# Will this change to a Trainium2 kernel pass its check?

The kernel runs 3 model parts in a row (electra, cnx2, lstm) on the 8 cores of one Trainium2 chip. It is written with Tile and Bass and kept as a source tree under src/, which a build step joins into one file. The check builds it, runs it in the instruction-level simulator with the race detector on, and compares the outputs with a reference. The source before the change passes.

## The change

~~~diff
--- a/src/cnx2/output.py
+++ b/src/cnx2/output.py
@@ -1,10 +1,12 @@
+from src.common.order import after
 from src.common.types import BF16, P
 from src.cnx2.config import CT, D, T
 TILES = T // P
 def rows(k, i):
-    x, y, ps = k.sb("l_xT"), k.sb(f"c_y{i % 2}"), k.ps(6 + i % 2, [P, D], BF16, "y1")
+    x, y, ps = k.sb("l_xT"), k.sb(f"c_y{i}"), k.ps(6 + i % 2, [P, D], BF16, "y1")
     for t in range(CT):
         k.nc.tensor.transpose(ps[:, t * P : (t + 1) * P], x[:, t, i * P : (i + 1) * P], k.sb("ident")[:, :])
     k.nc.scalar.copy(y[:], ps[:])
-    k.nc.sync.dma_start(out=k.outs[1][i * P : (i + 1) * P, :], in_=y[:])
+def store(k, i, gate):
+    after(k, k.nc.sync.dma_start(out=k.outs[1][i * P : (i + 1) * P, :], in_=k.sb(f"c_y{i}")[:]), gate, "between exchanges")
 
--- a/src/cnx2/plan.py
+++ b/src/cnx2/plan.py
@@ -35,7 +35,7 @@
 SPANS = [
     Span("c_mask", (P, WIDE), F32, "begin", "c0_sum"),
     Span("c_yT", (P, CT, OWN), BF16, "c1_sum", "l_recur"),
-    *[Span(f"c_y{i}", (P, D), BF16, "l_recur", "l_recur") for i in range(2)],
+    *[Span(f"c_y{i}", (P, D), BF16, "l_recur", "l_recur") for i in range(T // P)],
     *block_spans(0),
     *block_spans(1),
 ]
--- a/src/electra/attention.py
+++ b/src/electra/attention.py
@@ -49,7 +49,8 @@
         if i + 1 < NT:
             normalize(k, i + 1)
         if i:
-            spin(k, 6 + i % 2, 1)
+            if i + 1 < NT:
+                spin(k, 6 + i % 2, 1)
             mix(k, i - 1)
     windows(k)
 
--- a/src/electra/qkv.py
+++ b/src/electra/qkv.py
@@ -16,7 +16,7 @@
         c = slice(h * HALF, (h + 1) * HALF)
         pairs = [(w[:, t, :], xT[:, t, c]) for t in range(KT)] + [(row[:, : 2 * E], ones[:1, :HALF])]
         group(k, qk[:, h, :HALF], pairs)
-        spin(k, 7, 2)
+        spin(k, 7, 4)
         nc.vector.tensor_single_scalar(k.sb("e_qT")[:, c], qk[:E, h, :HALF], SCALE, ALU.mult)
         nc.scalar.activation(k.sb("e_kT")[:, c], qk[E:, h, :HALF], ACT.Copy)
 def values(k):
--- a/src/lstm/plan.py
+++ b/src/lstm/plan.py
@@ -29,10 +29,10 @@
     *[Span(f"l_wback{r}_raw", (P, GATES, HS), BF16, *RAW[2 + r // 6]) for r in range(KR)],
     *[Span(f"l_win{t}", (P, CH, GATES, CU), BF16, RAW[t // 6][1], "l_recur") for t in range(KT)],
     *[Span(f"l_wback{r}", (P, CH, GATES, CU), BF16, RAW[2 + r // 6][1], "l_recur") for r in range(KR)],
-    Span("l_bin_raw", (1, GATES, HS), BF16, "c1_down", "l_begin"),
+    Span("l_bin_raw", (1, GATES, HS), BF16, "c0_conv", "l_begin"),
     Span("l_bin", (1, CH, GATES, CU), BF16, "l_begin", "l_recur"),
-    Span("l_h0", (B, H), BF16, "c1_down", "l_begin"),
-    Span("l_c0", (P, HS), BF16, "c1_down", "l_begin"),
+    Span("l_h0", (B, H), BF16, "c0_conv", "l_begin"),
+    Span("l_c0", (P, HS), BF16, "c0_conv", "l_begin"),
     Span("l_off", (P, 1), F32, "c0_conv", "c1_up"),
     Span("l_iota", (P, CT, HS), F32, "c0_up", "c1_up"),
     Span("l_sel", (P, CT, HS), BF16, "c1_up", "l_out"),
@@ -44,8 +44,8 @@
     *[Span(f"l_t{i}", (P, 3, CU), F32, "l_begin", "l_recur") for i in range(2)],
     *[Span(f"l_hb{i}", (P, CU), BF16, "l_begin", "l_recur") for i in range(2)],
     *[Span(f"l_hs{i}", (CU, P), BF16, "l_begin", "l_recur") for i in range(2)],
-    Span("l_wo", (P, KR, HS), BF16, "c1_down", "l_out"),
-    Span("l_brow", (1, HS + H), BF16, "c1_down", "l_out"),
+    Span("l_wo", (P, KR, HS), BF16, "c0_down", "l_out"),
+    Span("l_brow", (1, HS + H), BF16, "c0_conv", "l_out"),
     *[Span(f"l_wmup{t}", (P, 3, FS), BF16, "c0_conv", "l_out") for t in range(HT // 3)],
     *[Span(f"l_wmdown{m}", (P, H), BF16, "c0_down", "l_out") for m in range(FM)],
     Span("l_pick", (ROWS, Q), BF16, "begin", "l_out"),
--- a/src/lstm/recur.py
+++ b/src/lstm/recur.py
@@ -1,18 +1,21 @@
+from src.common.warm import spin
 from src.lstm.cell import update
 from src.lstm.config import B, CH, CU, STEPS
 from src.lstm.gates import Gates
+REST = 4
 AHEAD = 6
 def first_gates(k):
     got = k.sb("l_xg")
     gates = Gates(k, 0, lambda t: got[:, 0, t, :B])
     gates.state(stop=False)
     return gates
-def run(k, now, between):
+def run(k, now, arrived, between):
     h, x = k.sb("l_h"), k.sb("l_xT")
     for step in range(STEPS):
         slot = h[:, step + 1].rearrange("p (a j) b -> p a (j b)", j=CH)
         with k.exchange.open(slot, stream="state") as port:
             now.state() if step else now.inputs(stop=True)
+            arrived(step)
             then = None
             if step + 1 < STEPS:
                 rows = slice((step + 1) * B, (step + 2) * B)
@@ -23,4 +26,5 @@
                 then.inputs()
             now = then
         between(step)
+        spin(k, 7, REST)
 
--- a/src/lstm/tail.py
+++ b/src/lstm/tail.py
@@ -11,49 +11,50 @@
     def turn(self, c):
         with norm.open_turn(self.k, c) as port:
             norm.turn(self.k, c, port)
+    def arrived(self, step):
+        if 0 < step <= c_output.TILES:
+            c_output.store(self.k, step - 1, self.k.stream.gate())
     def between(self, step):
         k = self.k
         if step < c_output.TILES:
             c_output.rows(k, step)
-        if step == 3:
+        elif step == 3:
             self.open_proj(0)
         elif step == 4:
             self.close_proj(0)
         elif step == 5:
             norm.normalize(k, 0)
+            self.open_proj(1)
         elif step == 6:
             self.turn(0)
         elif step == 7:
             mlp.up(k, 0, (0, 1))
         elif step == 8:
             mlp.up(k, 0, (2,))
-            self.open_proj(1)
+            self.close_proj(1)
         elif step == 9:
-            self.close_proj(1)
-            mlp.partial(k, 0, (0,))
+            norm.normalize(k, 1)
+            mlp.partial(k, 0)
         elif step == 10:
-            norm.normalize(k, 1)
-            mlp.partial(k, 0, (1, 2))
             with mlp.open_down(k, 0) as port:
                 mlp.scatter(k, 0, port)
+            self.turn(1)
+            self.open_proj(2)
         elif step == 11:
-            self.open_proj(2)
-            norm.turned(k, 1)
+            mlp.up(k, 1)
     def rest(self):
         k = self.k
-        with norm.open_turn(k, 1) as port:
-            norm.gather(k, 1, port)
-        output.rows(k, 0)
         self.close_proj(2)
         with norm.open_turn(k, 2) as port:
-            mlp.up(k, 1)
+            mlp.partial(k, 1)
+            spin(k, 2, 3)
             norm.normalize(k, 2)
-            mlp.partial(k, 1, (0,))
             norm.turn(k, 2, port)
-        mlp.partial(k, 1, (1, 2))
         with mlp.open_down(k, 1) as port:
             mlp.scatter(k, 1, port)
-        opened, src = output.open_send(k, range(1), "out0", behind=plan.of(k, 2, "nTa")[:1, 0, 0, :1])
+        output.rows(k, 0)
+        output.rows(k, 1)
+        opened, src = output.open_send(k, range(2), "out0", behind=plan.of(k, 2, "nTa")[:1, 0, 0, :1])
         with opened as send:
             send([src])
         with mlp.open_down(k, 2) as port:
@@ -61,13 +62,12 @@
             mlp.partial(k, 2)
             mlp.scatter(k, 2, port)
         output.store(k, 0)
-        output.rows(k, 1)
+        output.store(k, 1)
         banks = output.open_rows(k, 2)
-        opened, src = output.open_send(k, range(1, 3), "out1")
+        opened, src = output.open_send(k, range(2, 3), "out1")
         with opened as send:
-            spin(k, 2, 6)
+            spin(k, 2, 8)
             output.close_rows(k, 2, banks)
             send([src])
-        output.store(k, 1)
         output.store(k, 2)
 
--- a/src/schedule.py
+++ b/src/schedule.py
@@ -50,16 +50,16 @@
     conv.take(k)
 LOADS = {
     "begin": (
-        lambda k, g: [l_plan.load_up(k, g, i) for i in range(4)],
-        lambda k, g: [l_plan.load_offset(k, g), l_plan.load_state(k, g, range(6))],
+        lambda k, g: [l_plan.load_offset(k, g), l_plan.load_small(k, g), *(l_plan.load_up(k, g, i) for i in range(4))],
+        lambda k, g: l_plan.load_state(k, g, range(6)),
     ),
     "up": (
         lambda k, g: l_plan.load_input(k, g, range(6, 12)),
         lambda k, g: l_plan.load_state(k, g, range(6, 12)),
     ),
     "down": (
-        lambda k, g: [l_plan.load_down(k, g, m) for m in range(3)],
-        lambda k, g: [l_plan.load_small(k, g), l_plan.load_proj(k, g)],
+        lambda k, g: [l_plan.load_proj(k, g), *(l_plan.load_down(k, g, m) for m in range(3))],
+        lambda k, g: None,
     ),
 }
 def block(k, b):
@@ -119,7 +119,7 @@
     spin(k, 6, 5)
     begin.take_input(k)
     tail = Tail(k)
-    recur.run(k, gates, tail.between)
+    recur.run(k, gates, tail.arrived, tail.between)
     k.stage("l_out")
     tail.rest()
 def run(k):
~~~

## Review

The diff moves the first stages of l_bin_raw, l_h0, l_c0, l_wo and l_brow in src/lstm/plan.py and moves their loads in src/schedule.py. How does the plan define spans and loads, and which loader writes which tile?

~~~text
$ cat -n src/lstm/plan.py | sed -n '1,80p'
1	import concourse.bass as bass
2	import numpy as np
3	from src.common.arena import Span
4	from src.common.params import Columns
5	from src.common.types import BF16, CORES, F32, P
6	from src.lstm.config import B, CH, CT, CU, FM, FS, GATES, H, HS, HT, IN, KR, KT, PARTS, POS, Q, ROWS, STEPS, T, ZW
7	COLS = Columns("l", dict(b_mup=FM, g_m=HT, b_m=HT), "c0_conv", "l_begin", "l_out")
8	RAW = (("e_ffn", "c0_conv"), ("c0_up", "c0_down"), ("c1_conv", "c1_conv"), ("c1_up", "c1_down"))
9	SETS = 2
10	def part_spans(c):
11	    l = f"l{c}_"
12	    return [
13	        Span(l + "z", (ROWS, ZW), F32, "l_recur", "l_out"),
14	        Span(l + "zr", (Q, CORES, ZW), F32, "l_recur", "l_out"),
15	        Span(l + "mv", (Q, 4), F32, "l_recur", "l_out"),
16	        Span(l + "n", (Q, H), BF16, "l_recur", "l_out"),
17	        Span(l + "nT", (P, HT, Q), BF16, "l_recur", "l_out"),
18	        Span(l + "nTa", (P, CORES, HT, Q), BF16, "l_recur", "l_out"),
19	        Span(l + "hid", (P, FM, ROWS), BF16, "l_recur", "l_out"),
20	        Span(l + "ys", (ROWS, H), BF16, "l_recur", "l_out"),
21	        Span(l + "yr", (ROWS, H), BF16, "l_recur", "l_out"),
22	    ]
23	def stream(c):
24	    return f"rows{c % SETS}"
25	def of(k, c, name):
26	    return k.sb(f"l{c % SETS}_{name}")
27	SPANS = [
28	    *[Span(f"l_win{t}_raw", (P, GATES, HS), BF16, *RAW[t // 6]) for t in range(KT)],
29	    *[Span(f"l_wback{r}_raw", (P, GATES, HS), BF16, *RAW[2 + r // 6]) for r in range(KR)],
30	    *[Span(f"l_win{t}", (P, CH, GATES, CU), BF16, RAW[t // 6][1], "l_recur") for t in range(KT)],
31	    *[Span(f"l_wback{r}", (P, CH, GATES, CU), BF16, RAW[2 + r // 6][1], "l_recur") for r in range(KR)],
32	    Span("l_bin_raw", (1, GATES, HS), BF16, "c1_down", "l_begin"),
33	    Span("l_bin", (1, CH, GATES, CU), BF16, "l_begin", "l_recur"),
34	    Span("l_h0", (B, H), BF16, "c1_down", "l_begin"),
35	    Span("l_c0", (P, HS), BF16, "c1_down", "l_begin"),
36	    Span("l_off", (P, 1), F32, "c0_conv", "c1_up"),
37	    Span("l_iota", (P, CT, HS), F32, "c0_up", "c1_up"),
38	    Span("l_sel", (P, CT, HS), BF16, "c1_up", "l_out"),
39	    Span("l_c", (P, CU), F32, "l_begin", "l_recur"),
40	    Span("l_xg", (P, CORES, CT, POS), BF16, "c1_down", "l_recur"),
41	    Span("l_xT", (P, CT, T), BF16, "l_begin", "l_out"),
42	    Span("l_h", (P, STEPS + 1, KR, B), BF16, "c1_sum", "l_out"),
43	    *[Span(f"l_s{i}", (P, GATES, CU), F32, "l_begin", "l_recur") for i in range(2)],
44	    *[Span(f"l_t{i}", (P, 3, CU), F32, "l_begin", "l_recur") for i in range(2)],
45	    *[Span(f"l_hb{i}", (P, CU), BF16, "l_begin", "l_recur") for i in range(2)],
46	    *[Span(f"l_hs{i}", (CU, P), BF16, "l_begin", "l_recur") for i in range(2)],
47	    Span("l_wo", (P, KR, HS), BF16, "c1_down", "l_out"),
48	    Span("l_brow", (1, HS + H), BF16, "c1_down", "l_out"),
49	    *[Span(f"l_wmup{t}", (P, 3, FS), BF16, "c0_conv", "l_out") for t in range(HT // 3)],
50	    *[Span(f"l_wmdown{m}", (P, H), BF16, "c0_down", "l_out") for m in range(FM)],
51	    Span("l_pick", (ROWS, Q), BF16, "begin", "l_out"),
52	    Span("l_y", (ROWS, PARTS, H), BF16, "begin", "l_out"),
53	    *COLS.spans,
54	    *[s for c in range(SETS) for s in part_spans(c)],
55	]
56	def specs(all8):
57	    return {
58	        "lstm_w_o": (None, all8),
59	        "lstm_b_o": (all8,),
60	        "lstm_w_mup": (None, all8),
61	        "lstm_b_mup": (all8,),
62	        "lstm_w_mdown": (all8, None),
63	    }
64	def load_input(k, gate, tiles):
65	    w = k.ins["lstm_w_in"][:, :].rearrange("(t p) (g n) -> p t g n", p=P, g=GATES)
66	    for t in tiles:
67	        win = k.sb(f"l_win{t}_raw")
68	        k.stream.load(win, [(win[:], w[:, t, :, bass.ds(k.pid * HS, HS)])], gate=gate)
69	def load_state(k, gate, tiles):
70	    w = k.ins["lstm_w_back"][:, :].rearrange("(p r) (g n) -> p r g n", p=P, g=GATES)
71	    for r in tiles:
72	        wback = k.sb(f"l_wback{r}_raw")
73	        k.stream.load(wback, [(wback[:], w[:, r, :, bass.ds(k.pid * HS, HS)])], gate=gate)
74	def load_small(k, gate):
75	    i, ld, mine = k.ins, k.stream.load, bass.ds(k.pid * HS, HS)
76	    b, h0, c0, row = (k.sb("l_" + x) for x in ("bin_raw", "h0", "c0", "brow"))
77	    ld(b, [(b[:], i["lstm_b_in"][:].rearrange("(o g n) -> o g n", o=1, g=GATES)[:, :, mine])], gate=gate)
78	    ld(h0, [(h0[:], i["lstm_h0"][:, :])], gate=gate)
79	    ld(c0, [(c0[B * j : B * (j + 1), :], i["lstm_c0"][:, mine]) for j in range(4)], gate=gate)
80	    vec = lambda name: i[name][:].rearrange("(o n) -> o n", o=1)
~~~

Lines 10-26 give two sets of part tiles, so parts 0 and 2 share tiles and streams, and lines 77-79 load l_bin_raw, l_h0 and l_c0, three of the tiles whose spans move. Following the LOADS hunk: in which stage does each load run, and what gate does it take?

~~~text
$ cat -n src/schedule.py | sed -n '14,93p'
14	    e_plan.load_first(k)
15	    consts.build(k)
16	    begin.pick(k)
17	    e_plan.load_rest(k)
18	    for b in range(2):
19	        c_plan.load_params(k, b)
20	    c_plan.load_mask(k)
21	    attention.prepare(k)
22	    e_plan.load_residual(k)
23	    e_output.clear(k)
24	    spin(k, 7, 7)
25	    k.stage("e_qkv")
26	    qkv.transpose_x(k)
27	    spin(k, 7, 3)
28	    qkv.project(k)
29	    k.stage("e_attn")
30	    with k.exchange.open(k.sb("e_mixT")[:]) as port:
31	        attention.attend(k)
32	        port.scatter(k.sb("e_mix")[:], "R (p a) S c -> S (R p) a c", a=4)
33	    k.nc.scalar.preload_act_table(ACT.Gelu_apprx_tanh)
34	    k.stage("e_proj")
35	    e_plan.COLS.build(k, 6)
36	    ps = proj.open_sums(k)
37	    c_plan.COLS[0].build(k, 7)
38	    spin(k, 5, 12)
39	    proj.project(k, ps)
40	    k.stage("e_ffn")
41	    gate = k.stream.gate()
42	    for b in range(2):
43	        c_plan.load_weights(k, b, gate)
44	    l_plan.load_input(k, gate, range(6))
45	    y = ffn.ffn(k)
46	    taps.build(k, 0)
47	    taps.bias(k, 0)
48	    k.stage("e_out")
49	    ffn.finish(k, y)
50	    conv.take(k)
51	LOADS = {
52	    "begin": (
53	        lambda k, g: [l_plan.load_up(k, g, i) for i in range(4)],
54	        lambda k, g: [l_plan.load_offset(k, g), l_plan.load_state(k, g, range(6))],
55	    ),
56	    "up": (
57	        lambda k, g: l_plan.load_input(k, g, range(6, 12)),
58	        lambda k, g: l_plan.load_state(k, g, range(6, 12)),
59	    ),
60	    "down": (
61	        lambda k, g: [l_plan.load_down(k, g, m) for m in range(3)],
62	        lambda k, g: [l_plan.load_small(k, g), l_plan.load_proj(k, g)],
63	    ),
64	}
65	def block(k, b):
66	    ex, loads = k.exchange.open, {name: lambda g, f=f: f[b](k, g) for name, f in LOADS.items()}
67	    with ex(k.sb(f"c{b}_hTa")[:]) as port:
68	        k.stage(f"c{b}_conv")
69	        loads["begin"](k.stream.gate())
70	        if b == 0:
71	            down.prepare(k)
72	        conv.run(k, b, port)
73	    if b == 0:
74	        c_plan.COLS[1].build(k, 6)
75	        e_output.rows(k)
76	        conv.residual(k)
77	        taps.bias(k, 1)
78	        taps.build(k, 1, range(4))
79	    name = "l_wback" if b else "l_win"
80	    place.place_six(k, name, 0, 3 if b else 4)
81	    spin(k, 7, 11)
82	    with ex(k.sb(f"c{b}_sums")[:]) as port:
83	        k.stage(f"c{b}_up")
84	        up.run(k, b, port, loads["up"])
85	    if b:
86	        begin.select(k)
87	        e_output.store(k)
88	    else:
89	        begin.count(k)
90	    spin(k, 7, 5)
91	    with ex(k.sb(f"c{b}_yr")[:]) as port:
92	        k.stage(f"c{b}_down")
93	        grn.scale(k, b)
~~~

The previous lines left open how placement and streams work. Following the names Span, spin, after and gate from the diff: where are these defined?

~~~text
$ grep -rnE '^\s*def |^class ' src/common
src/common/params.py:3:class Columns:
src/common/params.py:4:    def __init__(self, name, sizes, born, built, dies):
src/common/params.py:15:    def load(self, k, sources, gate=None):
src/common/params.py:19:    def build(self, k, bank):
src/common/params.py:24:    def tile(self, k):
src/common/params.py:26:    def col(self, k, key, i=0):
src/common/params.py:29:    def cols(self, k, key):
src/common/transpose.py:2:def blocks(k, bank, src, rows, width, which, name):
src/common/clear.py:1:def clear(k, slots):
src/common/warm.py:2:def turn_over(k, ps, count):
src/common/warm.py:6:def spin(k, bank, count):
src/common/section.py:2:class Flag:
src/common/section.py:3:    def __init__(self, k, name):
src/common/section.py:5:    def raise_by(self, inst):
src/common/section.py:9:class Section:
src/common/section.py:10:    def __init__(self, k, name):
src/common/section.py:12:    def flag(self, name):
src/common/section.py:20:    def done(self, inst, flag):
src/common/section.py:22:    def wait(self, engine, flag, count):
src/common/section.py:27:    def after(self, inst, flag, count):
src/common/section.py:30:    def finished(self, flag, *tiles):
src/common/section.py:34:def section(k, name):
src/common/arena.py:8:class Span:
src/common/arena.py:15:    def bytes(self):
src/common/arena.py:20:    def meets(self, other):
src/common/arena.py:22:def place(spans):
src/common/arena.py:35:class Arena:
src/common/arena.py:36:    def __init__(self, tc, stack, spans):
src/common/arena.py:44:    def stage(self, name):
src/common/arena.py:47:    def __call__(self, name):
src/common/arena.py:53:    def bank(self, first, shape, dtype, name):
src/common/stream.py:4:class Stream:
src/common/stream.py:5:    def __init__(self, k):
src/common/stream.py:8:    def gate(self, behind=None):
src/common/stream.py:13:    def load(self, tile, pairs, queue="sp", gate=None):
src/common/order.py:3:def after(k, late, early, reason):
src/common/consts.py:14:def build(k):
src/common/matmul.py:2:def group(k, out, pairs, start=True, stop=True):
src/common/matmul.py:7:def turned(k, out, blocks):
src/common/matmul.py:10:def copy(k, out, in_, act):
(66 lines in all)
~~~

Block 0 takes the first lambda of each LOADS pair and block 1 the second (schedule.py:66); the begin loads take a stream gate in stage c0_conv or c1_conv (lines 68-69). Following the grep hit at src/common/arena.py:8-53: how are bytes assigned, and what bounds them?

~~~text
$ cat -n src/common/arena.py | sed -n '1,62p'
1	from dataclasses import dataclass
2	import concourse.bass as bass
3	from src.common.stages import ORDER, STAGES
4	from src.common.types import BANK, size_of
5	ALIGN = 64
6	LIMIT = 207 * 1024
7	@dataclass(frozen=True)
8	class Span:
9	    name: str
10	    shape: tuple
11	    dtype: object
12	    born: str
13	    dies: str
14	    @property
15	    def bytes(self):
16	        n = size_of(self.dtype)
17	        for d in self.shape[1:]:
18	            n *= d
19	        return -(-n // ALIGN) * ALIGN
20	    def meets(self, other):
21	        return ORDER[self.born] <= ORDER[other.dies] and ORDER[other.born] <= ORDER[self.dies]
22	def place(spans):
23	    placed, at = [], {}
24	    for s in sorted(spans, key=lambda s: (-s.bytes, ORDER[s.born], s.name)):
25	        assert s.name not in at, s.name
26	        taken = sorted((at[t.name], at[t.name] + t.bytes) for t in placed if s.meets(t))
27	        off = 0
28	        for lo, hi in taken:
29	            if off + s.bytes <= lo:
30	                break
31	            off = max(off, hi)
32	        at[s.name] = off
33	        placed.append(s)
34	    return at
35	class Arena:
36	    def __init__(self, tc, stack, spans):
37	        self.spans = {s.name: s for s in spans}
38	        self.at = place(spans)
39	        self.top = max(self.at[s.name] + s.bytes for s in spans)
40	        assert self.top <= LIMIT, f"the plan needs {self.top} bytes of {LIMIT}"
41	        self.sbuf = stack.enter_context(tc.tile_pool(name="arena", bufs=1))
42	        self.psum = stack.enter_context(tc.tile_pool(name="banks", bufs=1, space=bass.MemoryType.PSUM))
43	        self.tiles, self.count, self.now = {}, 0, 0
44	    def stage(self, name):
45	        assert ORDER[name] >= self.now, name
46	        self.now = ORDER[name]
47	    def __call__(self, name):
48	        s = self.spans[name]
49	        assert ORDER[s.born] <= self.now <= ORDER[s.dies], f"{name} is not in use in stage {STAGES[self.now]}"
50	        if name not in self.tiles:
51	            self.tiles[name] = self.sbuf.tile(list(s.shape), s.dtype, name=name, offset=self.at[name])
52	        return self.tiles[name]
53	    def bank(self, first, shape, dtype, name):
54	        self.count += 1
55	        return self.psum.tile(list(shape), dtype, name=f"{name}_{self.count}", offset=first * BANK)
~~~

The earlier grep placed Stream and after in src/common/stream.py and src/common/order.py. Following gate() in the new arrived hunk: what does it order?

~~~text
$ grep -rnE . src/common/stream.py
1:from src.common.order import after
2:from src.common.types import F32
3:RING = 16
4:class Stream:
5:    def __init__(self, k):
6:        self.k, self.count = k, 0
7:        self.ring = [k.tc.alloc_semaphore(f"stream_{i}") for i in range(RING)]
8:    def gate(self, behind=None):
9:        if behind is None:
10:            return self.k.nc.tensor.nop()
11:        ps = self.k.ps(7, [1, 1], F32, "probe")
12:        return self.k.nc.tensor.matmul(ps[:, :], behind, behind, start=True, stop=True)
13:    def load(self, tile, pairs, queue="sp", gate=None):
14:        sem = self.ring[self.count % RING]
15:        self.count += 1
16:        engine = {"sp": self.k.nc.sync, "act": self.k.nc.scalar}[queue]
17:        with self.k.tc.tile_critical(name="load", done={(sem, 16 * len(pairs)): [tile[:]]}) as section:
18:            for out, in_ in pairs:
19:                engine.dma_start(out=out, in_=in_).then_inc(sem, 16)
20:        if gate:
21:            after(self.k, section, gate, "loads run between exchanges")
~~~

The tail hunk in src/lstm/tail.py reorders the parts while lines 10-26 of the plan reuse tiles of part 0 for part 2. Following open_proj, close_proj in the tail hunk: which banks and which tiles do they use?

~~~text
$ cat -n src/lstm/proj.py | sed -n '1,60p'
1	from src.common.types import BF16, F32, P
2	from src.lstm.config import B, CT, HS, KR, PART, Q, ZP
3	from src.lstm.plan import of, stream
4	class Sums:
5	    def __init__(self, k, c):
6	        self.k, self.c = k, c
7	        self.ps = k.ps(3, [P, HS], F32, "z")
8	    def term(self, lhsT, rhs, start=False, stop=False):
9	        for t in range(PART):
10	            out = self.ps[B * t : B * (t + 1), :]
11	            self.k.nc.tensor.matmul(out, lhsT(self.c * PART + t), rhs, start=start, stop=stop, tile_position=(0, B * t))
12	    def inputs(self):
13	        k, x = self.k, self.k.sb("l_xT")
14	        self.term(lambda t: k.sb("ones")[:1, :B], k.sb("l_brow")[:, :HS], start=True)
15	        for i in range(CT):
16	            self.term(lambda t: x[:, i, t * B : (t + 1) * B], k.sb("l_sel")[:, i, :])
17	    def states(self):
18	        h, w = self.k.sb("l_h"), self.k.sb("l_wo")
19	        for r in range(KR):
20	            self.term(lambda t: h[:, t + 1, r, :], w[:, r, :], stop=r == KR - 1)
21	def send(k, c, ps):
22	    z = of(k, c, "z")
23	    k.nc.vector.bn_stats(z[:, ZP:], ps[:])
24	    k.nc.scalar.copy(z[:, :ZP].bitcast(BF16), ps[:])
25	    with k.exchange.open(of(k, c, "zr")[:], stream=stream(c)) as port:
26	        port.scatter(z[:], "R (S q) n -> S q R n", q=Q)
27	def open_part(k, c):
28	    sums = Sums(k, c)
29	    sums.inputs()
30	    return sums
31	def close_part(k, c, sums):
32	    sums.states()
33	    send(k, c, sums.ps)
~~~

The two sends now cover range(2) and then range(2, 3) instead of range(1) and then range(1, 3). Following output.rows, open_send and store in the tail hunk: what tiles, banks and rows do these touch?

~~~text
$ cat -n src/lstm/output.py | sed -n '1,70p'
1	from src.common.clear import clear as clear_slots
2	from src.common.matmul import copy, group
3	from src.common.types import BF16, F32, P
4	from src.lstm.config import HS, NN, NW, Q, ROWS, ZP
5	from src.lstm.plan import of
6	def open_rows(k, c):
7	    zr, banks = of(k, c, "zr"), []
8	    for n in range(NN):
9	        ps = k.ps((4, 5, 6, 7)[n], [P, NW], F32, "last")
10	        bias = k.sb("l_brow")[:, HS + n * NW : HS + (n + 1) * NW]
11	        group(k, ps[:Q, :], [(k.sb("ones")[:1, :Q], bias)], stop=False)
12	        z = zr[:, 2 * n : 2 * n + 2, :ZP].bitcast(BF16)
13	        group(k, ps[:Q, :].rearrange("p (r n) -> p r n", n=HS), [(k.sb("ident")[:Q, :Q], z)], start=False, stop=False)
14	        banks.append(ps)
15	    return banks
16	def close_rows(k, c, banks):
17	    y, out = of(k, c, "yr"), k.sb("l_y")
18	    for n, ps in enumerate(banks):
19	        cols = slice(n * NW, (n + 1) * NW)
20	        group(k, ps[:Q, :], [(k.sb("l_pick")[:], y[:, cols])], start=False)
21	        copy(k, out[:Q, c, cols], ps[:Q, :], act=n % 2)
22	def rows(k, c):
23	    close_rows(k, c, open_rows(k, c))
24	def clear(k):
25	    clear_slots(k, k.sb("l_y")[:])
26	def open_send(k, parts, stream, behind=None):
27	    y = k.sb("l_y")[:, parts.start : parts.stop, :]
28	    return k.exchange.open_rank0([(y, lambda r: y[r * Q : (r + 1) * Q])], stream, behind), y[:Q]
29	def store(k, c):
30	    k.nc.sync.dma_start(out=k.outs[2][c * ROWS : (c + 1) * ROWS, :], in_=k.sb("l_y")[:, c, :])
~~~

Lines 23-26 of proj.py send z of part 2 into l0_zr while line 13 of output.py reads l0_zr for part 0. Lines 22-34 of the arena place by first fit, and line 40 asserts the limit of 207 KiB; stream.py:14 reuses 16 semaphores. Does tail.py before the change read part 0 before close_proj(2)?

~~~text
$ cat -n src/lstm/tail.py | sed -n '1,75p'
1	from src.cnx2 import output as c_output
2	from src.common.warm import spin
3	from src.lstm import mlp, norm, output, plan, proj
4	class Tail:
5	    def __init__(self, k):
6	        self.k, self.sums = k, {}
7	    def open_proj(self, c):
8	        self.sums[c] = proj.open_part(self.k, c)
9	    def close_proj(self, c):
10	        proj.close_part(self.k, c, self.sums.pop(c))
11	    def turn(self, c):
12	        with norm.open_turn(self.k, c) as port:
13	            norm.turn(self.k, c, port)
14	    def between(self, step):
15	        k = self.k
16	        if step < c_output.TILES:
17	            c_output.rows(k, step)
18	        if step == 3:
19	            self.open_proj(0)
20	        elif step == 4:
21	            self.close_proj(0)
22	        elif step == 5:
23	            norm.normalize(k, 0)
24	        elif step == 6:
25	            self.turn(0)
26	        elif step == 7:
27	            mlp.up(k, 0, (0, 1))
28	        elif step == 8:
29	            mlp.up(k, 0, (2,))
30	            self.open_proj(1)
31	        elif step == 9:
32	            self.close_proj(1)
33	            mlp.partial(k, 0, (0,))
34	        elif step == 10:
35	            norm.normalize(k, 1)
36	            mlp.partial(k, 0, (1, 2))
37	            with mlp.open_down(k, 0) as port:
38	                mlp.scatter(k, 0, port)
39	        elif step == 11:
40	            self.open_proj(2)
41	            norm.turned(k, 1)
42	    def rest(self):
43	        k = self.k
44	        with norm.open_turn(k, 1) as port:
45	            norm.gather(k, 1, port)
46	        output.rows(k, 0)
47	        self.close_proj(2)
48	        with norm.open_turn(k, 2) as port:
49	            mlp.up(k, 1)
50	            norm.normalize(k, 2)
51	            mlp.partial(k, 1, (0,))
52	            norm.turn(k, 2, port)
53	        mlp.partial(k, 1, (1, 2))
54	        with mlp.open_down(k, 1) as port:
55	            mlp.scatter(k, 1, port)
56	        opened, src = output.open_send(k, range(1), "out0", behind=plan.of(k, 2, "nTa")[:1, 0, 0, :1])
57	        with opened as send:
58	            send([src])
59	        with mlp.open_down(k, 2) as port:
60	            mlp.up(k, 2)
61	            mlp.partial(k, 2)
62	            mlp.scatter(k, 2, port)
63	        output.store(k, 0)
64	        output.rows(k, 1)
65	        banks = output.open_rows(k, 2)
66	        opened, src = output.open_send(k, range(1, 3), "out1")
67	        with opened as send:
68	            spin(k, 2, 6)
69	            output.close_rows(k, 2, banks)
70	            send([src])
71	        output.store(k, 1)
72	        output.store(k, 2)
~~~

The hazards named are l0_zr overwritten before output.rows(k, 0), arena space or overlap, ring semaphore reuse, and peers' writes in exchanges. Following norm.normalize and turn in the tail hunk: do they write zr or keep a copy of it for part 0?

~~~text
$ cat -n src/lstm/norm.py | sed -n '1,60p'
1	from src.common import norms
2	from src.common.types import BF16
3	from src.lstm.config import EPS, HS, HT, Q, ZP
4	from src.lstm.plan import COLS, of, stream
5	def normalize(k, c):
6	    zr, n, mv = of(k, c, "zr"), of(k, c, "n"), of(k, c, "mv")
7	    norms.finish(k, zr[:, :, ZP:], Q, EPS, mv)
8	    norms.apply(k, n[:].rearrange("p (r n) -> p r n", n=HS), zr[:, :, :ZP].bitcast(BF16), Q, mv)
9	def turned(k, c):
10	    norms.turned(k, (5, 6), of(k, c, "n"), HT - 2, Q, COLS.cols(k, "g_m"), COLS.cols(k, "b_m"), of(k, c, "nT"))
11	def gather(k, c, port):
12	    port.gather(of(k, c, "nT")[:], "R p t c -> S p R t c")
13	def turn(k, c, port):
14	    turned(k, c)
15	    gather(k, c, port)
16	def open_turn(k, c):
17	    return k.exchange.open(of(k, c, "nTa")[:], stream=stream(c))
~~~

The exchange hands peers the receiving tile, and the earlier lines did not show what orders a peer's write after local reads. Following exchange.open: which file defines the exchange, and where?

~~~text
$ grep -rnE 'def (open|open_rank0|scatter|gather|_.*)\(|class .*(Exchange|Port|Stream)|def load_|stream\.load|\bld\(' src
src/electra/proj.py:8:    def __init__(self, k, banks, name):
src/electra/plan.py:42:def load_first(k):
src/electra/plan.py:43:    i, load = k.ins, k.stream.load
src/electra/plan.py:53:def load_rest(k):
src/electra/plan.py:54:    i, load = k.ins, k.stream.load
src/electra/plan.py:66:def load_residual(k):
src/cnx2/plan.py:47:def load_params(k, b):
src/cnx2/plan.py:53:def load_mask(k):
src/cnx2/plan.py:57:    k.stream.load(mask, [(mask[:], table[bass.ds(k.pid, 1), :].partition_broadcast(P))])
src/cnx2/plan.py:58:def load_weights(k, b, gate):
src/cnx2/plan.py:59:    i, ld = k.ins, k.stream.load
src/cnx2/plan.py:61:    ld(wu, [(wu[:], i[f"cnx2_w_up{b}"][:, :].rearrange("(t p) n -> p t n", p=P))], gate=gate)
src/cnx2/plan.py:62:    ld(wd, [(wd[:], i[f"cnx2_w_down{b}"][:, :].rearrange("(m p) n -> p m n", p=P))], gate=gate)
src/common/params.py:4:    def __init__(self, name, sizes, born, built, dies):
src/common/params.py:18:        k.stream.load(raw, [(at(key), sources[key]) for key in self.sizes], gate=gate)
src/common/section.py:3:    def __init__(self, k, name):
src/common/section.py:10:    def __init__(self, k, name):
src/common/arena.py:36:    def __init__(self, tc, stack, spans):
src/common/arena.py:47:    def __call__(self, name):
src/common/stream.py:4:class Stream:
src/common/stream.py:5:    def __init__(self, k):
src/common/exchange.py:6:class Port:
src/common/exchange.py:7:    def __init__(self, c, dst):
src/common/exchange.py:9:    def gather(self, src, pattern, **sizes):
src/common/exchange.py:11:    def scatter(self, src, pattern, **sizes):
src/common/exchange.py:13:    def _send(self, src, **word):
src/common/exchange.py:16:class Exchange:
src/common/exchange.py:17:    def __init__(self, k):
src/common/exchange.py:20:    def open(self, dst, stream=None):
src/common/exchange.py:24:    def open_rank0(self, slots, stream="out", behind=None):
src/common/kernel.py:5:    def __init__(self, tc, ins, outs, stack, spans):
src/lstm/gates.py:4:    def __init__(self, k, step, x):
src/lstm/proj.py:5:    def __init__(self, k, c):
src/lstm/norm.py:11:def gather(k, c, port):
src/lstm/tail.py:5:    def __init__(self, k):
src/lstm/mlp.py:18:def scatter(k, c, port):
src/lstm/plan.py:64:def load_input(k, gate, tiles):
src/lstm/plan.py:68:        k.stream.load(win, [(win[:], w[:, t, :, bass.ds(k.pid * HS, HS)])], gate=gate)
src/lstm/plan.py:69:def load_state(k, gate, tiles):
src/lstm/plan.py:73:        k.stream.load(wback, [(wback[:], w[:, r, :, bass.ds(k.pid * HS, HS)])], gate=gate)
(55 lines in all)
~~~

Tail.py:46-47 ran output.rows(k, 0) before close_proj(2); norm.py:5-8 reads zr and writes n, with no copy of zr in view. Following the grep hit at src/common/exchange.py:16-24: does an open transfer into l0_zr order a later local read?

~~~text
$ cat -n src/common/exchange.py | sed -n '1,60p'
1	from contextlib import contextmanager
2	from concourse import mybir
3	from concourse.replica_groups import get_cc_xor_peer_info
4	from src.common.types import CORES, GROUP
5	ARMS = 256
6	class Port:
7	    def __init__(self, c, dst):
8	        self.c, self.dst = c, dst
9	    def gather(self, src, pattern, **sizes):
10	        self._send(src, repeat=pattern, sizes=sizes or None)
11	    def scatter(self, src, pattern, **sizes):
12	        self._send(src, rearrange=pattern, sizes=sizes or None)
13	    def _send(self, src, **word):
14	        inc = self.c.remote_dma_broadcast_einops(self.dst, src, remote_sem=self.c.sems[0], **word)
15	        self.c.wait_inc(self.c.sems[0], inc, acquire=[self.dst])
16	class Exchange:
17	    def __init__(self, k):
18	        self.k = k
19	    @contextmanager
20	    def open(self, dst, stream=None):
21	        with self.k.tc.collective(replica_groups=GROUP, shared_outs=[dst], sems=1, stream=stream) as c:
22	            yield Port(c, dst)
23	    @contextmanager
24	    def open_rank0(self, slots, stream="out", behind=None):
25	        wholes, tc = [whole for whole, _ in slots], self.k.tc
26	        if behind is not None:
27	            self.k.nc.gpsimd.tensor_copy(self.k.sb("scrap")[:1, :1], behind)
28	        with tc.collective(replica_groups=GROUP, shared_outs=wholes, sems=1, stream=stream) as c:
29	            def send(sources):
30	                for arm in tc.SwitchCoreId([mybir.EngineType.Pool], n=ARMS):
31	                    rank = arm.logical % CORES
32	                    if rank:
33	                        to = peer(arm, rank)
34	                        for (_, slot), src in zip(slots, sources):
35	                            c.remote_dma(
36	                                slot(rank), src, remote_sem=c.sems[0],
37	                                pid=to.peer_pid, routing_id=to.peer_routing_id, dma_engine_mask=to.peer_dma_mask,
38	                            )
39	                    else:
40	                        c.wait_entry_barrier(synchronizes=wholes)
41	                        queues = sum(peer(arm, r, sender=r).peer_dma_mask.bit_count() for r in range(1, CORES))
42	                        c.wait_inc(c.sems[0], queues * len(slots), acquire=wholes)
43	            yield send
44	def peer(arm, xor, sender=0):
45	    return get_cc_xor_peer_info(arm.logical ^ sender, xor, node_id_4=arm.node_id_4)
~~~

The arena limit is 207 KiB and the part count was not yet printed. Following SETS and the sizes in the plan's import: what is PARTS, which decides the parts that share l0_zr?

~~~text
$ grep -rnE = src/lstm/config.py
2:STEPS = 12
3:B = 32
4:T = STEPS * B
5:H = 1536
6:IN = 768
7:KT = 2 * IN // P
8:CT = IN // P
9:HS = H // CORES
10:KR = H // P
11:HT = H // P
12:GATES = 4
13:CH = 4
14:CU = HS // CH
15:FF = 3072
16:FS = FF // CORES
17:FM = FS // P
18:EPS = 1e-5
19:POS = 48
20:PART = 4
21:PARTS = STEPS // PART
22:ROWS = PART * B
23:Q = ROWS // CORES
24:ZP = HS // 2
25:ZW = ZP + 6
26:NW = 2 * HS
27:NN = H // NW
~~~

exchange.py:13-15 has the port send and then call wait_inc with the receiving tile in acquire=. config.py gives STEPS = 12 and PART = 4, so PARTS = 12 // 4 = 3, against SETS = 2. The arena total and ring semaphore reuse were not closed by the lines read.

## Verdict

1. The change loads small LSTM tiles earlier, delays c_y stores and reorders parts 0 to 2 in Tail.rest.
2. Part tiles come in SETS = 2 (plan.py:9, 25-26), and PARTS = 12 // 4 = 3. Parts 0 and 2 therefore share l0_zr.
3. output.py:7 and 12-13 add zr of part c as the residual. norm.normalize reads the same zr and writes n; no copy of zr is seen.
4. Before, tail.py:46 ran output.rows(k, 0) ahead of close_proj(2) at line 47, so the residual of part 0 was read first.
5. Now close_proj(2) comes first. proj.py:31-33 and 21-26 scatter z of part 2 into l0_zr; exchange.py:13-15 sends and names that tile in acquire= of wait_inc. The later output.rows(k, 0) is ordered after this arrival, likely by Tile, so no race is expected: it reads z of part 2. Rows 0 to 127 of outs[2] (ROWS = 4 * 32) get the wrong residual. This weighs most and fires.
6. yr of part 0 is still read before open_down(2), so only the residual is mixed up.
7. Still open: arena space under 207 KiB (arena.py:40) with longer spans and a third c_y tile; reuse of the 16 ring semaphores (stream.py:14) under the new load order; the gate of the c_y stores. c_y gets its own tile per row block, which removes reuse there. These weigh less than step 5.

Forecast: wrong values.

## The check

~~~text
tile_stack_electra_cnx2_lstm.py: 46 modules, 1435 lines
Relative error of output 0 in the simulator: 4.383e-03
Relative error of output 1 in the simulator: 5.747e-03
Relative error of output 2 in the simulator: 6.429e-01
E   AssertionError: relative error 6.429079e-01 > 2e-2 in output 2
E   assert 0.6429079405090768 < 0.02
1 failed
~~~

## Finding the cause

Output 2 alone fails, with relative error 6.429079e-01, while outputs 0 and 1 stay below 2e-2. Following mlp.up, partial and open_down in Tail: which banks and part tiles do these use?

~~~text
$ cat -n src/lstm/mlp.py | sed -n '1,40p'
1	from src.common.matmul import copy, group
2	from src.common.types import ACT, F32, P
3	from src.lstm.config import FM, H, HT, Q, ROWS
4	from src.lstm.plan import COLS, of, stream
5	def up(k, c, tiles=range(FM)):
6	    n, hid = of(k, c, "nTa"), of(k, c, "hid")
7	    for m in tiles:
8	        ps = k.ps(6 + m % 2, [P, ROWS], F32, "mup")
9	        group(k, ps[:], [(k.sb(f"l_wmup{t // 3}")[:, t % 3, m * P : (m + 1) * P], n[:, :, t, :]) for t in range(HT)])
10	        k.nc.scalar.activation(hid[:, m, :], ps[:], ACT.Relu, bias=COLS.col(k, "b_mup", m))
11	def partial(k, c, parts=range(H // 512)):
12	    hid, ys = of(k, c, "hid"), of(k, c, "ys")
13	    for n in parts:
14	        cols = slice(n * 512, (n + 1) * 512)
15	        ps = k.ps((7, 4, 5)[n], [P, 512], F32, "mdown")
16	        group(k, ps[:], [(hid[:, m, :], k.sb(f"l_wmdown{m}")[:, cols]) for m in range(FM)])
17	        copy(k, ys[:, cols], ps[:], act=n % 2)
18	def scatter(k, c, port):
19	    port.scatter(of(k, c, "ys")[:], "R (S q) n -> S (R q) n", q=Q)
20	def down(k, c, port):
21	    partial(k, c)
22	    scatter(k, c, port)
23	def open_down(k, c):
24	    return k.exchange.open(of(k, c, "yr")[:], stream=stream(c))
~~~

The changed Tail is now in src/. Following the two calls output.rows(k, 0) and close_proj(2) in it: at which lines do they stand, and what lies between them?

~~~text
$ cat -n src/lstm/tail.py | sed -n '14,73p'
14	    def arrived(self, step):
15	        if 0 < step <= c_output.TILES:
16	            c_output.store(self.k, step - 1, self.k.stream.gate())
17	    def between(self, step):
18	        k = self.k
19	        if step < c_output.TILES:
20	            c_output.rows(k, step)
21	        elif step == 3:
22	            self.open_proj(0)
23	        elif step == 4:
24	            self.close_proj(0)
25	        elif step == 5:
26	            norm.normalize(k, 0)
27	            self.open_proj(1)
28	        elif step == 6:
29	            self.turn(0)
30	        elif step == 7:
31	            mlp.up(k, 0, (0, 1))
32	        elif step == 8:
33	            mlp.up(k, 0, (2,))
34	            self.close_proj(1)
35	        elif step == 9:
36	            norm.normalize(k, 1)
37	            mlp.partial(k, 0)
38	        elif step == 10:
39	            with mlp.open_down(k, 0) as port:
40	                mlp.scatter(k, 0, port)
41	            self.turn(1)
42	            self.open_proj(2)
43	        elif step == 11:
44	            mlp.up(k, 1)
45	    def rest(self):
46	        k = self.k
47	        self.close_proj(2)
48	        with norm.open_turn(k, 2) as port:
49	            mlp.partial(k, 1)
50	            spin(k, 2, 3)
51	            norm.normalize(k, 2)
52	            norm.turn(k, 2, port)
53	        with mlp.open_down(k, 1) as port:
54	            mlp.scatter(k, 1, port)
55	        output.rows(k, 0)
56	        output.rows(k, 1)
57	        opened, src = output.open_send(k, range(2), "out0", behind=plan.of(k, 2, "nTa")[:1, 0, 0, :1])
58	        with opened as send:
59	            send([src])
60	        with mlp.open_down(k, 2) as port:
61	            mlp.up(k, 2)
62	            mlp.partial(k, 2)
63	            mlp.scatter(k, 2, port)
64	        output.store(k, 0)
65	        output.store(k, 1)
66	        banks = output.open_rows(k, 2)
67	        opened, src = output.open_send(k, range(2, 3), "out1")
68	        with opened as send:
69	            spin(k, 2, 8)
70	            output.close_rows(k, 2, banks)
71	            send([src])
72	        output.store(k, 2)
~~~

Mlp.py:15 uses banks 7, 4 and 5 and line 8 banks 6 and 7, while the sums of proj.py:7 sit in bank 3. tail.py:47 precedes line 55, so zr of part 0 is replaced before output.rows(k, 0) reads it. Does reading it first bring output 2 under the limit?

The check names output 2 with relative error 6.429079e-01, above 2e-2. PARTS is 3 and SETS is 2, so plan.of gives parts 0 and 2 the same tile l0_zr. output.rows(k, 0) adds l0_zr as the residual (output.py:7 and 12-13). The change moved this call from before self.close_proj(2) to src/lstm/tail.py:55, behind that call at line 47. close_proj(2) scatters z of part 2 into l0_zr (proj.py:22-26), so rows(k, 0) adds the residual of part 2 to the mlp result of part 0. The arrival is acquired, so the read is ordered and no race is reported, but the first 128 rows of output 2 are wrong. The patch puts output.rows(k, 0) back ahead of self.close_proj(2) and leaves the joint send of parts 0 and 1.

~~~diff
--- a/src/lstm/tail.py
+++ b/src/lstm/tail.py
@@ -44,6 +44,7 @@
             mlp.up(k, 1)
     def rest(self):
         k = self.k
+        output.rows(k, 0)
         self.close_proj(2)
         with norm.open_turn(k, 2) as port:
             mlp.partial(k, 1)
@@ -52,7 +53,6 @@
             norm.turn(k, 2, port)
         with mlp.open_down(k, 1) as port:
             mlp.scatter(k, 1, port)
-        output.rows(k, 0)
         output.rows(k, 1)
         opened, src = output.open_send(k, range(2), "out0", behind=plan.of(k, 2, "nTa")[:1, 0, 0, :1])
         with opened as send:
~~~

The kernel likely builds and passes: outputs 0 and 1 stay near 4.4e-03 and 5.7e-03, and output 2 falls below 2e-2, because part 0 again gets its own residual. A second fault in output 2 hidden by this one is possible but less likely.

~~~text
tile_stack_electra_cnx2_lstm.py: 46 modules, 1435 lines
Relative error of output 0 in the simulator: 4.383e-03
Relative error of output 1 in the simulator: 5.747e-03
Relative error of output 2 in the simulator: 6.816e-03
1 passed
~~~

The fix was run again with one part left out at a time (lines of the changed kernel):
- src/lstm/tail.py:47: needed; without it: E   AssertionError: relative error 5.753789e-01 > 2e-2 in output 2
- src/lstm/tail.py:55: needed; without it: E   AssertionError: relative error 6.429079e-01 > 2e-2 in output 2

## Why

In src/lstm/plan.py, SETS = 2 while PARTS is 3, so parts 0 and 2 share l0_zr. output.open_rows adds that tile as the residual. The change put output.rows(k, 0) behind self.close_proj(2), which scatters z of part 2 into l0_zr, so part 0 got part 2's residual. Output 2 then had relative error 6.429e-01; with the call moved back ahead of close_proj(2), it fell to 6.816e-03 and the check passed. Keeping the late call as well as the early one gave 6.429079e-01 again, the value of the failing run, which ties the failure to the late call.

In these runs, output 2 was right where the only call of rows(k, 0) came before close_proj(2) refilled l0_zr, and wrong where a call of rows(k, 0) followed that refill.

Read before the verdict: src/lstm/plan.py:1-80, src/schedule.py:14-93, src/common/arena.py:1-62, src/lstm/proj.py:1-60, src/lstm/output.py:1-70, src/lstm/tail.py:1-75, src/lstm/norm.py:1-60, src/common/exchange.py:1-60.
